# Will this change to a Trainium2 kernel pass its check?

The kernel runs 3 model parts in a row (whispd, granmoe, helium) on the 8 cores of one Trainium2 chip. It is written with Tile and Bass and kept as a source tree under src/, which a build step joins into one file. The check builds it, runs it in the instruction-level simulator with the race detector on, and compares the outputs with a reference. The source before the change passes.

## The change

~~~diff
--- a/src/schedule.py
+++ b/src/schedule.py
@@ -47,16 +47,18 @@
     norms.first_gains(k)
     norms.turn_in(k)
     cross_kv.product_keys(k, 0, index)
+    consts.around_values(k)
+    cross_kv.product_values(k, 0, index)
+    cross_kv.values_copied(k, 0)
     qkv.seed(k)
     biases.keys(k)
-    consts.around_values(k)
     biases.keys_kept(k)
     cross_kv.keys_copied(k, 0)
-    cross_kv.product_values(k, 0, index)
-    cross_kv.values_copied(k, 0)
     qkv.queries(k, index)
     qkv.keys(k, index)
+    biases.values(k)
     qkv.values(k, index)
+    warm.spin(k, 4, bank=7)
     self_attn.scores(k)
     self_attn.maxima(k)
     cross_kv.turned(k, 1, index)
@@ -64,7 +66,7 @@
     consts.below_keys(k, 0, 4)
     warm.spin(k, 6, bank=0)
     self_attn.rows(k)
-    biases.values(k)
+    biases.values_kept(k)
     self_attn.shift(k)
     warm.spin(k, 5, bank=0)
     self_attn.mix(k)
--- a/src/whispd/biases.py
+++ b/src/whispd/biases.py
@@ -20,8 +20,9 @@
     for n, first in enumerate((B_CV, B_V)):
         last = row(k.pe, bank[:, 192 * n : 192 * n + 192], t.ones[0:1, 0:128], t.rows[0:1, first : first + 192], opens=n == 0)
     last.then_inc(k.sem("bias.pe"), 1)
+def values_kept(k):
     wait(k, k.dve, ("bias.pe", 2))
-    k.dve.tensor_copy(out=t.v_bias[:].rearrange("p n v -> p (n v)"), in_=bank[:, 0:384]).then_inc(k.sem("bias.dve"), 1)
+    k.dve.tensor_copy(out=k.t.v_bias[:].rearrange("p n v -> p (n v)"), in_=k.ps[1][:, 0:384]).then_inc(k.sem("bias.dve"), 1)
 def keys_out(k, out, bank, n, width, sem):
     t, dve = k.t, k.dve
     both = bank[0:E, 0 : 2 * width].rearrange("e (h r) -> e h r", h=2)
~~~

## Review

The change moves value products earlier, splits biases.values and adds a warm.spin on bank 7. What order do the calls in src/schedule.py have around the changed lines?

~~~text
$ cat -n src/schedule.py | sed -n '1,80p'
1	from src import pace
2	from src.common import consts, exchange, stream, tables, vectors, warm
3	from src.common.order import wait
4	from src.granmoe import combine, experts, fold
5	from src.granmoe import loads as granmoe_loads
6	from src.granmoe import tokens as granmoe_tokens
7	from src.helium import attend, cache, output
8	from src.helium import loads as helium_loads
9	from src.helium import qkv as helium_qkv
10	from src.helium import tokens as helium_tokens
11	from src.whispd import biases, cross_attn, cross_kv, cross_q, handover, loads, mlp, norms, out_proj, qkv, self_attn
12	NORM = 32
13	def emit(k):
14	    every = loads.weights(k) + granmoe_loads.weights(k) + helium_loads.weights(k)
15	    pace.set(every)
16	    index = {load.name: i for i, load in enumerate(every)}
17	    enter(k, every)
18	    whispd(k, index)
19	    granmoe(k, index)
20	    helium(k, index)
21	    settle(k)
22	def enter(k, every):
23	    for name in ("gain", "keys"):
24	        vectors.fetch(k, k.act, name, loads.group(k, name))
25	    stream.issue(k, every)
26	    tables.logs(k)
27	    k.locate()
28	    wait(k, k.pe, ("consts.warm", 1))
29	    warm.spin(k, 32, bank=3, on=k.t.turn_all)
30	    vectors.fetch(k, k.pool, "values", loads.group(k, "values"))
31	    consts.emit(k)
32	    vectors.fetch(k, k.pool, "out", loads.below_x(k))
33	    exchange.meet(k)
34	    for name in ("cross", "mlp"):
35	        vectors.fetch(k, k.pool, name, loads.group(k, name))
36	def whispd(k, index):
37	    self_attention(k, index)
38	    cross_attention(k, index)
39	    feed_forward(k, index)
40	def self_attention(k, index):
41	    t = k.t
42	    wait(k, k.pe, ("consts.pool", 1), ("consts.dve", 2))
43	    norms.statistics(k, index)
44	    norms.normalize(k)
45	    cross_kv.turned(k, 0, index)
46	    cross_kv.lifted(k, 0)
47	    norms.first_gains(k)
48	    norms.turn_in(k)
49	    cross_kv.product_keys(k, 0, index)
50	    qkv.seed(k)
51	    biases.keys(k)
52	    consts.around_values(k)
53	    biases.keys_kept(k)
54	    cross_kv.keys_copied(k, 0)
55	    cross_kv.product_values(k, 0, index)
56	    cross_kv.values_copied(k, 0)
57	    qkv.queries(k, index)
58	    qkv.keys(k, index)
59	    qkv.values(k, index)
60	    self_attn.scores(k)
61	    self_attn.maxima(k)
62	    cross_kv.turned(k, 1, index)
63	    cross_kv.lifted(k, 1)
64	    consts.below_keys(k, 0, 4)
65	    warm.spin(k, 6, bank=0)
66	    self_attn.rows(k)
67	    biases.values(k)
68	    self_attn.shift(k)
69	    warm.spin(k, 5, bank=0)
70	    self_attn.mix(k)
71	    cross_kv.product_keys(k, 1, index)
72	    warm.spin(k, 8, bank=3)
73	    self_attn.turned(k)
74	    cross_kv.keys_copied(k, 1)
75	    out_proj.gather(k, "heads", t.mix_t, t.mix_all, ("self.dve", 7))
76	    source_tiles(k, index)
77	    out_proj.project(k, "heads", index, "wo", t.mix_all)
78	def source_tiles(k, index):
79	    for i in range(1, 6):
80	        if i < 5:
~~~

The change splits biases.values at the wait on bias.pe. Which bank, semaphores and engines do the functions of src/whispd/biases.py use?

~~~text
$ cat -n src/whispd/biases.py | sed -n '1,60p'
1	from src.common.kinds import ADD
2	from src.common.matmul import row
3	from src.common.order import wait
4	from src.whispd.config import B_CK, B_CV, B_K, B_V, E
5	def keys(k):
6	    t, bank = k.t, k.ps[5]
7	    for n, first in enumerate((B_CK, B_K)):
8	        for h in range(3):
9	            at, column = E if h == 1 else 0, 3 * n + h
10	            last = row(k.pe, bank[at : at + E, column : column + 1], t.rows[0:1, first + h * E : first + h * E + E], t.ones[0:1, 0:1], opens=column < 2)
11	    last.then_inc(k.sem("bias.pe"), 1)
12	def keys_kept(k):
13	    wait(k, k.dve, ("bias.pe", 1))
14	    by_head = k.ps[5][:, 0:6].rearrange("e (n h) -> e n h", n=2)
15	    for some, heads in ((slice(0, E), slice(0, 3, 2)), (slice(E, 2 * E), slice(1, 2))):
16	        k.dve.tensor_copy(out=k.t.k_bias[some, :, heads], in_=by_head[some, :, heads]).then_inc(k.sem("bias.dve"), 1)
17	def values(k):
18	    t, bank = k.t, k.ps[1]
19	    wait(k, k.pe, ("vec.values", 32))
20	    for n, first in enumerate((B_CV, B_V)):
21	        last = row(k.pe, bank[:, 192 * n : 192 * n + 192], t.ones[0:1, 0:128], t.rows[0:1, first : first + 192], opens=n == 0)
22	    last.then_inc(k.sem("bias.pe"), 1)
23	    wait(k, k.dve, ("bias.pe", 2))
24	    k.dve.tensor_copy(out=t.v_bias[:].rearrange("p n v -> p (n v)"), in_=bank[:, 0:384]).then_inc(k.sem("bias.dve"), 1)
25	def keys_out(k, out, bank, n, width, sem):
26	    t, dve = k.t, k.dve
27	    both = bank[0:E, 0 : 2 * width].rearrange("e (h r) -> e h r", h=2)
28	    wide = t.k_bias[0:E, n, 0:3:2].rearrange("e (h o) -> e h o", o=1).broadcast_to([E, 2, width])
29	    dve.tensor_tensor(out=out[:, 0:3:2, :], in0=both, in1=wide, op=ADD).then_inc(sem, 1)
30	    dve.tensor_scalar(out=out[:, 1, :], in0=bank[E : 2 * E, 0:width], scalar1=t.k_bias[E : 2 * E, n, 1:2], scalar2=None, op0=ADD).then_inc(sem, 1)
~~~

biases.values writes PSUM bank 1 columns 0 to 383 and the copy waits for bias.pe 2; other schedule lines now lie between them. Open hazards: bank 1 reuse, bias.dve counts, bank 7 in warm.spin, consts.around_values order. Which banks and waits does cross_kv use?

~~~text
$ cat -n src/whispd/cross_kv.py | sed -n '1,80p'
1	from src.common import exchange
2	from src.common.matmul import chain
3	from src.common.order import wait
4	from src.common.stream import need
5	from src.common.transpose import turn
6	from src.whispd import biases
7	from src.whispd.config import E, HEADS, WIDE
8	from src.whispd.qkv import pair_and_third
9	OWN = 6
10	PIECES = ((0, 2, 0), (2, 4, 1), (4, 5, 1), (5, 6, 1))
11	ARRIVED = [2 * exchange.ACROSS * sum(n == m for _, _, m in PIECES) for n in (0, 1)]
12	KEYS = (6, 0, 6, 5, 6, 5)
13	VALUES = (0, 2, 3, 2, 3, 2)
14	def values(t, i):
15	    return t.values_c[:, i, 0 : HEADS * WIDE].rearrange("p (h e) -> p h e", h=HEADS)
16	def turned(k, i, index):
17	    t = k.t
18	    need(k, k.pe, index, f"mem.{(0, 1, 1, 3, 3, 3)[i]}")
19	    wait(k, k.pe, ("kv.mem_t", i))
20	    turn(k.pe, [(k.pb[7][:, c * 128 : c * 128 + 128], t.mem[:, i, c:768:6]) for c in range(6)], t.ident).then_inc(k.sem("kv.turned"), 1)
21	def lifted(k, i):
22	    t = k.t
23	    wait(k, k.act, ("kv.turned", i + 1), ("kv.pv", max(i - 1, 0)))
24	    k.act.copy(out=t.mem_t[:, i % 2], in_=k.pb[7][:, 0:768].rearrange("p (c r) -> p c r", c=6)).then_inc(k.sem("kv.mem_t"), 1)
25	def product_keys(k, i, index):
26	    t, ps, mem_t = k.t, k.ps[KEYS[i]], k.t.mem_t[:, i % 2]
27	    if i == 0:
28	        need(k, k.pe, index, "wck.0")
29	    wait(k, k.pe, ("kv.keys", max(2 * i - 2, 0)), ("kv.mem_t", i + 1))
30	    for n, (out, cols) in enumerate(pair_and_third(ps, 128)):
31	        last = chain(k.pe, out, [(t.wck[:, c, cols], mem_t[:, c, :]) for c in range(6)], opens=n == 0)
32	    last.then_inc(k.sem("kv.pk"), 1)
33	def product_values(k, i, index):
34	    t, mem_t = k.t, k.t.mem_t[:, i % 2]
35	    if i == 0:
36	        need(k, k.pe, index, "wcv.0")
37	    wait(k, k.pe, ("kv.vals", max(i - 1, 0)), ("kv.mem_t", i + 1))
38	    chain(k.pe, k.ps[VALUES[i]][:, 0:192], [(mem_t[:, c, :], t.wcv[:, c, :]) for c in range(6)], opens=True).then_inc(k.sem("kv.pv"), 1)
39	def keys_copied(k, i):
40	    wait(k, k.dve, ("kv.pk", i + 1), ("bias.dve", 2))
41	    biases.keys_out(k, k.t.keys_c[0:E, i], k.ps[KEYS[i]], 0, 128, k.sem("kv.keys"))
42	def values_copied(k, i):
43	    wait(k, k.act, ("kv.pv", i + 1), *((("consts.dve", 3),) if i == 0 else ()))
44	    by_head = k.ps[VALUES[i]][:, 0:192].rearrange("r (h e) -> r h e", h=HEADS)
45	    k.act.copy(out=values(k.t, i)[:, :, 0:E], in_=by_head).then_inc(k.sem("kv.vals"), 1)
46	def piece(k, n):
47	    t, (lo, hi, count) = k.t, PIECES[n]
48	    wait(k, k.pool, ("kv.keys", 2 * hi), ("kv.vals", hi))
49	    flat = lambda ap: ap.rearrange("p i h e -> p (i h e)")
50	    exchange.across_halves(k, f"kv.in{count}", [
51	        (flat(t.keys_c[0:E, OWN + lo : OWN + hi]), flat(t.keys_c[0:E, lo:hi])),
52	        tuple(t.values_c[:, a + lo : a + hi].rearrange("p i w -> p (i w)") for a in (OWN, 0)),
53	    ])
~~~

biases.values writes PSUM bank 1 columns 0 to 383; its rows now come ahead of qkv.values, while its copy stays behind self_attn.rows. Which banks, waits and increments does src/whispd/qkv.py hold in seed, queries, keys and values?

~~~text
$ cat -n src/whispd/qkv.py | sed -n '1,80p'
1	from src.common.kinds import ds
2	from src.common.matmul import chain, row
3	from src.common.order import wait
4	from src.common.prenorm import ORDER, ready
5	from src.common.stream import need
6	from src.whispd import biases
7	from src.whispd.config import B_Q, E, ROWS
8	def pair_and_third(bank, n):
9	    return ((bank[:, 0:n], slice(0, 2 * E)), (bank[0:E, n : 2 * n], slice(2 * E, 3 * E)))
10	def seed(k):
11	    wait(k, k.pe, ("vec.keys", 48))
12	    for i, (out, cols) in enumerate(pair_and_third(k.ps[4], ROWS)):
13	        row(k.pe, out, k.t.rows[0:1, B_Q + cols.start : B_Q + cols.stop], k.t.ones[0:1, 0:ROWS], opens=i == 0)
14	def queries(k, index):
15	    t, act, bank = k.t, k.sem("qkv.act"), k.ps[4]
16	    need(k, k.pe, index, "wq.0")
17	    mine = ds(k.at.pe_rows, ROWS)
18	    for out, cols in pair_and_third(bank, ROWS):
19	        for c in ORDER:
20	            if cols.start == 0:
21	                ready(k, k.pe, "ln_a", c)
22	            last = chain(k.pe, out, [(t.wq[:, c, cols], t.h_t[:, c, mine])])
23	    last.then_inc(k.sem("qkv.pe"), 1)
24	    k.act.wait_ge(k.sem("qkv.pe"), 1)
25	    k.act.copy(out=t.queries[0:E, 0:3:2, :], in_=bank[0:E, 0 : 2 * ROWS].rearrange("e (h q) -> e h q", h=2)).then_inc(act, 1)
26	    k.act.copy(out=t.queries[0:E, 1, :], in_=bank[E : 2 * E, 0:ROWS]).then_inc(act, 1)
27	def keys(k, index):
28	    t, pe = k.t, k.pe
29	    need(k, pe, index, "wk.0")
30	    for i, (out, cols) in enumerate(pair_and_third(k.ps[2], 2 * ROWS)):
31	        last = chain(pe, out, [(t.wk[:, c, cols], t.h_t[:, c, :]) for c in range(6)], opens=i == 0)
32	    last.then_inc(k.sem("qkv.pe"), 1)
33	    wait(k, k.dve, ("qkv.pe", 2), ("bias.dve", 2))
34	    biases.keys_out(k, t.keys[0:E], k.ps[2], 1, 2 * ROWS, k.sem("qkv.dve"))
35	def values(k, index):
36	    t, pe, bank = k.t, k.pe, k.ps[3]
37	    need(k, pe, index, "wv.0")
38	    for j in range(2):
39	        last = chain(pe, bank[0:ROWS, j * 192 : j * 192 + 192], [(t.h_t[:, c, j * 96 : j * 96 + 96], t.wv[:, c, :]) for c in range(6)], opens=j == 0)
40	    last.then_inc(k.sem("qkv.pe"), 1)
41	    k.act.wait_ge(k.sem("qkv.pe"), 3)
42	    k.act.copy(out=t.values[:, :, :, 0:E], in_=bank[0:ROWS, 0:384].rearrange("r (j h e) -> r j h e", j=2, h=3)).then_inc(k.sem("qkv.act"), 1)
~~~

The lines of src/whispd/biases.py show bank 1 written by the PE and copied by the DVE. Which banks, waits and increments does src/whispd/self_attn.py hold in scores, maxima, rows, shift and mix?

~~~text
$ cat -n src/whispd/self_attn.py | sed -n '1,80p'
1	from src.common import softmax
2	from src.common.kinds import ds
3	from src.common.matmul import chain
4	from src.common.order import wait
5	from src.common.transpose import turn
6	from src.whispd.config import E, HEADS, ROWS, SCALE, WIDE
7	SHIFTED = (4, 2)
8	def scores(k):
9	    t, ps, pe = k.t, k.ps, k.pe
10	    ident = t.ident[0:ROWS, 0:ROWS]
11	    wait(k, pe, ("consts.pool", 3), ("consts.dve", 3), ("qkv.act", 2), ("qkv.dve", 2))
12	    for bank, heads in ((4, (0, 1)), (2, (2,))):
13	        n = len(heads)
14	        wide = t.mask[:, ds(k.at.pe_mask, 192)].rearrange("q (o r) -> q o r", o=1).broadcast_to([ROWS, n, 192])
15	        chain(pe, ps[bank][0:ROWS, 0 : n * 192].rearrange("q (h r) -> q h r", h=n), [(ident, wide)], opens=True)
16	        for i, h in enumerate(heads):
17	            last = chain(pe, ps[bank][0:ROWS, i * 192 : i * 192 + 192], [(t.queries[:, h, :], t.keys[:, h, :])])
18	        last.then_inc(k.sem("self.pe"), 1)
19	def maxima(k):
20	    t, ps = k.t, k.ps
21	    done, dve = k.sem("self.pe"), k.sem("self.dve")
22	    k.dve.wait_ge(done, 1)
23	    softmax.negated_max(k.dve, t.neg[:, 0:2], ps[4][0:ROWS, 0:384].rearrange("q (h r) -> q h r", h=2)).then_inc(dve, 1)
24	    k.dve.wait_ge(done, 2)
25	    softmax.negated_max(k.dve, t.neg[:, 2:3], ps[2][0:ROWS, 0:192]).then_inc(dve, 1)
26	def rows(k):
27	    t, ps, pe = k.t, k.ps, k.pe
28	    done = k.sem("self.pe")
29	    wait(k, pe, ("self.dve", 2))
30	    for h in range(HEADS):
31	        last = softmax.max_row(pe, ps[5][E : E + 1, h * 96 : h * 96 + 96], t.neg[:, h : h + 1], t.ident)
32	    last.then_inc(done, 1)
33	    k.act.wait_ge(done, 3)
34	    k.act.copy(out=t.queries[E : E + 1], in_=ps[5][E : E + 1, 0:288].rearrange("e (h q) -> e h q", h=3)).then_inc(k.sem("self.act"), 1)
35	def shift(k):
36	    t, ps, pe = k.t, k.ps, k.pe
37	    done = k.sem("self.pe")
38	    strip = t.mask_t[:].rearrange("r j q -> r (j q)")
39	    for j, bank in enumerate(SHIFTED):
40	        hidden = strip[:, ds(k.at.pe_mask + 96 * j, 96)].rearrange("r (o q) -> r o q", o=1).broadcast_to([ROWS, HEADS, 96])
41	        chain(pe, ps[bank][0:ROWS, 0:288].rearrange("r (h q) -> r h q", h=3), [(t.ident[0:ROWS, 0:ROWS], hidden)], opens=True)
42	    wait(k, pe, ("self.act", 1))
43	    for j, bank in enumerate(SHIFTED):
44	        for h in range(HEADS):
45	            last = chain(pe, ps[bank][0:ROWS, h * 96 : h * 96 + 96], [(t.keys[:, h, j * 96 : j * 96 + 96], t.queries[:, h, :])])
46	        last.then_inc(done, 1)
47	        k.act.wait_ge(done, 4 + j)
48	        softmax.weights(k.act, t.probs[:, j, :], ps[bank][0:ROWS, 0:288], SCALE).then_inc(k.sem("self.act"), 1)
49	def mix(k):
50	    t, ps, pe = k.t, k.ps, k.pe
51	    done = k.sem("self.pe")
52	    wait(k, pe, ("qkv.act", 3))
53	    for j in range(2):
54	        wait(k, pe, ("self.act", 2 + j))
55	        for h in range(HEADS):
56	            last = chain(pe, ps[5][0:ROWS, h * WIDE : h * WIDE + WIDE], [(t.probs[:, j, h * 96 : h * 96 + 96], t.values[:, j, h, :])], opens=j == 0 and h == 0)
57	    last.then_inc(done, 1)
58	    wait(k, k.dve, ("self.pe", 6), ("bias.dve", 3))
59	    mixed = ps[5][0:ROWS, 0 : HEADS * WIDE].rearrange("q (h e) -> q h e", h=HEADS)
60	    softmax.divide(k.dve, t.mixed[:].rearrange("q (h e) -> q h e", h=HEADS), mixed, t.inverse[:], k.sem("self.dve"), 2, t.v_bias[0:ROWS, 1, :])
61	def turned(k):
62	    t, done = k.t, k.sem("self.pe")
63	    wait(k, k.pe, ("self.dve", 6))
64	    turn(k.pe, [(k.pb[4][0:32, j * 96 : j * 96 + 96], t.mixed[:, j:192:6]) for j in range(6)], t.ident).then_inc(done, 1)
65	    k.dve.wait_ge(done, 7)
66	    k.dve.tensor_copy(out=t.mix_t[:], in_=k.pb[4][0:32, 0:576]).then_inc(k.sem("self.dve"), 1)
~~~

The change adds warm.spin with count 4 on bank 7, a bank that the printed schedule lines do not pass to spin elsewhere. What does warm.spin write, and what does it wait for?

~~~text
$ cat -n src/common/warm.py | sed -n '1,40p'
1	def spin(k, count, bank=7, on=None):
2	    on = k.t.ident if on is None else on
3	    for _ in range(count):
4	        k.pe.matmul(k.ps[bank][:, 0:128], lhsT=on[:], rhs=on[:], start=True, stop=True, skip_group_check=True)
~~~

The change moves consts.around_values two places earlier, ahead of qkv.seed and biases.keys. Which engines, semaphores and tiles does src/common/consts.py use there and in below_keys?

~~~text
$ cat -n src/common/consts.py | sed -n '1,80p'
1	from src.common.kinds import ADD, FREE, GE, NE
2	from src.common.order import wait
3	HIDDEN = -float(2**100)
4	def emit(k):
5	    t, dve, pool, d = k.t, k.dve, k.pool, k.sem("consts.dve")
6	    dve.memset(t.turn_all[:], 1.0).then_inc(k.sem("consts.warm"), 1)
7	    dve.memset(t.ident[:], 0.0)
8	    dve.memset(t.seat[0:96], 0.0)
9	    dve.memset(t.seat[96:97], 1.0)
10	    dve.memset(t.mask[:, 0:192], 0.0)
11	    dve.memset(t.mask[:, 192:288], HIDDEN)
12	    dve.memset(t.mask_t[:, 0:2, :], 0.0)
13	    dve.memset(t.mask_t[:, 2, :], HIDDEN).then_inc(d, 1)
14	    dve.memset(t.ones_col[:], 1.0)
15	    dve.memset(t.quarter[:], 0.25)
16	    for tensor, value in ((t.keys, 1.0), (t.queries, 0.0), (t.queries_c, 0.0)):
17	        dve.memset(tensor[64:128], value)
18	    dve.memset(t.ones[:], 1.0).then_inc(d, 1)
19	    wait(k, pool, ("consts.dve", 1))
20	    selects = ((t.ident[:], NE, 1, 128), (t.mask[:, 96:192], GE, 1, 96), (t.mask_t[:, 1, :], GE, -1, 96), (t.seat[0:96], NE, 1, 96))
21	    for step, (out, op, sign, n) in enumerate(selects):
22	        wait(k, pool, ("consts.pool", step))
23	        fill = 1.0 if op == NE else HIDDEN
24	        pool.affine_select(out=out, in_=out, compare_op=op, fill=fill, base=0, pattern=[[-sign, n]], channel_multiplier=sign).then_inc(k.sem("consts.pool"), 1)
25	def around_values(k):
26	    k.dve.memset(k.t.values[:, :, :, 64], 1.0)
27	    k.dve.memset(k.t.values_c[:, 0:6, 64:208], 1.0).then_inc(k.sem("consts.dve"), 1)
28	def below_keys(k, lo, hi):
29	    k.dve.memset(k.t.keys_c[64:128, lo:hi], 1.0).then_inc(k.sem("consts.below"), hi - lo)
30	def emit_folds(k):
31	    t, dve, d = k.t, k.dve, k.sem("consts.dve")
32	    with k.nc.allow_low_precision(reason="sums of one 1 and zeros"):
33	        for out, rows, n in ((t.fold24, 96, 24), (t.fold16, 128, 16), (t.fold3, 24, 3)):
34	            copies = t.ident[0:rows, 0:rows].rearrange("r (c i) -> r i c", i=n)
35	            dve.tensor_reduce(out=out[:], in_=copies, axis=FREE, op=ADD).then_inc(d, 1)
36	        dve.tensor_tensor(out=t.batch[:], in0=t.ident[0:64, 0:24], in1=t.ident[0:64, 32:56], op=ADD).then_inc(d, 1)
37	    wait(k, dve, ("consts.dve", 7))
38	    dve.memset(t.strip[:], 0.0).then_inc(d, 1)
39	    wait(k, dve, ("consts.dve", 8))
40	    dve.tensor_copy(out=t.strip[:, 168:192], in_=t.ident[0:24, 0:24]).then_inc(d, 1)
~~~

biases.py increments bias.pe and bias.dve; the split moves the PE rows earlier, while the copy with its bias.dve increment keeps its place in the DVE work. Which lines of src/ wait for or increment bias.pe and bias.dve, or use v_bias and k_bias?

~~~text
$ grep -rnE 'bias\.(pe|dve)|v_bias|k_bias' src
src/whispd/cross_attn.py:98:    bias, at = t.v_bias[0:ROWS, 0, :], 0
src/whispd/cross_kv.py:40:    wait(k, k.dve, ("kv.pk", i + 1), ("bias.dve", 2))
src/whispd/biases.py:11:    last.then_inc(k.sem("bias.pe"), 1)
src/whispd/biases.py:13:    wait(k, k.dve, ("bias.pe", 1))
src/whispd/biases.py:16:        k.dve.tensor_copy(out=k.t.k_bias[some, :, heads], in_=by_head[some, :, heads]).then_inc(k.sem("bias.dve"), 1)
src/whispd/biases.py:22:    last.then_inc(k.sem("bias.pe"), 1)
src/whispd/biases.py:23:    wait(k, k.dve, ("bias.pe", 2))
src/whispd/biases.py:24:    k.dve.tensor_copy(out=t.v_bias[:].rearrange("p n v -> p (n v)"), in_=bank[:, 0:384]).then_inc(k.sem("bias.dve"), 1)
src/whispd/biases.py:28:    wide = t.k_bias[0:E, n, 0:3:2].rearrange("e (h o) -> e h o", o=1).broadcast_to([E, 2, width])
src/whispd/biases.py:30:    dve.tensor_scalar(out=out[:, 1, :], in0=bank[E : 2 * E, 0:width], scalar1=t.k_bias[E : 2 * E, n, 1:2], scalar2=None, op0=ADD).then_inc(sem, 1)
src/whispd/plan.py:21:    ("k_bias", [128, 2, 3], F32),
src/whispd/plan.py:22:    ("v_bias", [128, 2, 192], BF16),
src/whispd/self_attn.py:58:    wait(k, k.dve, ("self.pe", 6), ("bias.dve", 3))
src/whispd/self_attn.py:60:    softmax.divide(k.dve, t.mixed[:].rearrange("q (h e) -> q h e", h=HEADS), mixed, t.inverse[:], k.sem("self.dve"), 2, t.v_bias[0:ROWS, 1, :])
src/whispd/out_proj.py:11:    wait(k, k.pe, ("vec.out", 32), ("consts.pool", 4), ("bias.dve", 3), ("kv.keys", 4))
src/whispd/qkv.py:33:    wait(k, k.dve, ("qkv.pe", 2), ("bias.dve", 2))
~~~

product_values now waits through need for wcv.0 ahead of qkv.seed. How does src/common/stream.py order the loads, and can a load wait for work behind the PE's new position?

~~~text
$ cat -n src/common/stream.py | sed -n '1,80p'
1	RING = 8
2	class Load:
3	    def __init__(self, name, dst, src, after=(), ahead=RING):
4	        self.name, self.dst, self.src, self.after, self.ahead, self.even = name, dst, src, after, ahead, ahead
5	def slot(k, i):
6	    return k.sem(f"stream.{i % RING}")
7	def complete(k, engine, i):
8	    engine.wait_ge(slot(k, i), 16 * (i // RING + 1))
9	def issue(k, loads, first=0, end=None):
10	    for i, load in list(enumerate(loads))[first:end]:
11	        if load.even < load.ahead:
12	            before = i - load.even
13	            k.sp.wait_op(slot(k, before), _even_only(k, 16 * (before // RING + 1)), "sem-ge")
14	        for name, count in load.after:
15	            k.sp.wait_ge(k.sem(name), count)
16	        for before in sorted({i - load.ahead, i - RING}):
17	            if before >= 0:
18	                complete(k, k.sp, before)
19	        k.sp.dma_start(out=load.dst, in_=load.src).then_inc(slot(k, i), 16)
20	def _even_only(k, count):
21	    if not hasattr(k, "sp_counts"):
22	        k.sp_counts, k.sp_rank = {}, k.sp.partition_id()
23	    if count not in k.sp_counts:
24	        k.sp_counts[count] = k.sp.snap(count - k.sp_rank % 2 * count)
25	    return k.sp_counts[count]
26	def need(k, engine, index, name):
27	    complete(k, engine, index[name])
~~~

stream.issue holds SP for after conditions and for slots eight loads back, so a load could block wcv.0. What does src/whispd/loads.py place ahead of wcv.0, and which transfers form groups keys and values?

~~~text
$ cat -n src/whispd/loads.py | sed -n '1,80p'
1	from src.common.stream import Load
2	from src.common.vectors import as_row, by_partition
3	from src.whispd import config as c
4	GAINS = {"g_a": c.GAIN_A, "b_a": c.BIAS_A, "g_c": c.GAIN_C, "b_c": c.BIAS_C, "g_m": c.GAIN_M, "b_m": c.BIAS_M}
5	ROWS = {"b_q": c.B_Q, "b_k": c.B_K, "b_v": c.B_V, "b_ck": c.B_CK, "b_cv": c.B_CV, "b_cq": c.B_CQ, "b_co": c.B_CO, "b_up": c.B_UP, "b_down": c.B_DOWN}
6	def vector(k, name):
7	    src = k.ins["whispd_" + name]
8	    if name in GAINS:
9	        return k.t.gains_in[:, GAINS[name] : GAINS[name] + 6], by_partition(src[:], 6)
10	    return k.t.rows[0:1, ROWS[name] : ROWS[name] + src.shape[0]], as_row(src[:])
11	GROUPS = {
12	    "gain": ("g_a", "b_a"),
13	    "keys": ("b_q", "b_ck", "b_k"),
14	    "values": ("b_cv", "b_v"),
15	    "cross": ("g_c", "b_c", "b_cq"),
16	    "mlp": ("b_co", "g_m", "b_m", "b_up", "b_down"),
17	}
18	def group(k, name):
19	    return [vector(k, v) for v in GROUPS[name]]
20	def below_x(k):
21	    return [(k.t.x[96:97, i, :], as_row(k.ins["whispd_b_o"][:])) for i in range(2)]
22	def _rows(k, dst, name, pieces=1):
23	    w, src, n = getattr(k.t, dst), k.ins["whispd_" + name].rearrange("(p c) n -> p c n", c=6), 6 // pieces
24	    return [Load(f"{dst}.{i}", w[:, n * i : n * i + n, :], src[:, n * i : n * i + n, :]) for i in range(pieces)]
25	def weights(k):
26	    mem = k.ins["whispd_mem"].rearrange("(p i) d -> p i d", p=128)
27	    mem = [Load(f"mem.{a}", k.t.mem[:, a:b, :], mem[:, a:b, :]) for a, b in ((0, 1), (1, 3), (3, 6))]
28	    down = k.ins["whispd_w_down"].rearrange("(m p) n -> p m n", p=128)
29	    down = [Load(f"wdown.{m}", k.t.wdown[:, m, :], down[:, m, :]) for m in range(6)]
30	    return [
31	        Load("x", k.t.x[0:96], k.ins["whispd_x"].rearrange("(p r) d -> r p d", p=2)),
32	        mem[0],
33	        *_rows(k, "wck", "w_ck"),
34	        *_rows(k, "wcv", "w_cv"),
35	        *_rows(k, "wq", "w_q"),
36	        *_rows(k, "wk", "w_k"),
37	        *_rows(k, "wv", "w_v"),
38	        mem[1],
39	        mem[2],
40	        *_rows(k, "wo", "w_o", 6),
41	        *_rows(k, "wcq", "w_cq"),
42	        *_rows(k, "wco", "w_co", 6),
43	        *_rows(k, "wup", "w_up", 6),
44	        *down,
45	    ]
~~~

out_proj.py line 11 waits for bias.dve 3, so it likely guards bank 1 after values_kept. Which banks does src/whispd/out_proj.py write, and is every write behind that wait?

~~~text
$ cat -n src/whispd/out_proj.py | sed -n '1,50p'
1	from src.common import exchange
2	from src.common.kinds import ds
3	from src.common.matmul import chain, row
4	from src.common.order import wait
5	from src.common.stream import need
6	from src.whispd.config import B_CO, ROWS
7	HALVES = ((0, 0, 512), (1, 512, 768))
8	COPY = {"heads": 1, "heads2": 2}
9	def seed_x(k, index):
10	    need(k, k.pe, index, "x")
11	    wait(k, k.pe, ("vec.out", 32), ("consts.pool", 4), ("bias.dve", 3), ("kv.keys", 4))
12	    x = k.t.x[:].rearrange("q p d -> q (p d)")
13	    for bank, lo, hi in HALVES:
14	        chain(k.pe, k.ps[bank][0:ROWS, 0 : hi - lo], [(k.t.seat[:], x[:, ds(k.at.pe_half + lo, hi - lo)])], opens=True)
15	def seed_bias(k):
16	    wait(k, k.pe, ("vec.mlp", 80), ("ln_c.dve", 5), ("ln_c.act", 3))
17	    for bank, lo, hi in HALVES:
18	        row(k.pe, k.ps[bank][0:ROWS, 0 : hi - lo], k.t.ones[0:1, 0:96], k.t.rows[0:1, B_CO + lo : B_CO + hi])
19	def gather(k, name, src, out, after):
20	    wait(k, k.pool, after, ("consts.pool", 4))
21	    exchange.within_half(k, name, lambda g, member: (out[32 * g : 32 * g + 32].rearrange("p j q -> p (j q)"), src[:]), COPY[name])
22	def project(k, name, index, weights, mixed):
23	    w = getattr(k.t, weights)
24	    for i in range(6):
25	        need(k, k.pe, index, f"{weights}.{i}")
26	    exchange.landed(k, k.pe, name, exchange.SENT)
27	    wait(k, k.pe, ("own", COPY[name]))
28	    for bank, lo, hi in HALVES:
29	        chain(k.pe, k.ps[bank][0:ROWS, 0 : hi - lo], [(mixed[:, j, :], w[:, j, lo:hi]) for j in range(6)]).then_inc(k.sem(name + ".pe"), 1)
30	def residual(k, name):
31	    return [(k.ps[bank][0:ROWS, 0 : hi - lo], lo, [(name + ".pe", bank + 1)]) for bank, lo, hi in HALVES]
~~~

wcv.0 stands fourth in src/whispd/loads.py, after x, mem.0 and wck.0. Does src/pace.py hang any of these first loads, or wq.0, wk.0 and wv.0, on work that now follows on the PE?

~~~text
$ cat -n src/pace.py | sed -n '1,30p'
1	from src.common.stream import RING
2	STEPS = (
3	    ("wco.0", 6, ()),
4	    ("wup.5", 8, (("kv.vals", 6),)),
5	    ("wd0.2", 8, (("cross.mix_t", 2),)),
6	    ("wd1.1", 8, (("mlp.part", 2),)),
7	    ("wd1.3", 8, (("hand.t", 2),)),
8	)
9	EVEN = ("wd0.1", 7)
10	def set(loads):
11	    steps, ahead, even = {name: (n, after) for name, n, after in STEPS}, loads[0].ahead, RING
12	    for load in loads:
13	        ahead, after = steps.pop(load.name, (ahead, ()))
14	        even = EVEN[1] if load.name == EVEN[0] else even
15	        load.ahead, load.even, load.after = ahead, min(ahead, even), (*after, *load.after)
16	    assert not steps, steps
~~~

seed_x writes bank 1 behind bias.dve 3, and pace.py starts its steps at wco.0. The lines read leave no hazard firing. Does the changed kernel pass the check?

## Verdict

1. Change: product_values(0) precedes qkv.seed and biases.keys on the PE; the value bias rows precede qkv.values; four spins hit bank 7. Act and DVE keep their order: no Act call passes Act work and no DVE call passes DVE work.
2. Deadlock: product_values(0) waits for wcv.0, the fourth load in loads.py; pace.py starts its steps at wco.0. Its kv.mem_t 1 wait was already met in product_keys(0). The rows wait for vec.values 32, two transfers, fetched by pool before consts.emit and exchange.meet. values_copied waits for consts.dve 3, from around_values, ahead of keys_kept on DVE. No cycle appears.
3. Bank 1, weightiest: formerly rows and copy were adjacent. Now values, spin 7, scores, turned(1), spin 0 and self_attn.rows intervene, using banks 3, 7, 4, 2, 7, 0 and 5. The copy still waits for bias.pe 2; mix and seed_x wait for bias.dve 3.
4. Bank 7: lifted(0) reads it; kv.mem_t 1 in product_keys(0) precedes the spin. turned(1) follows on the PE and turns over the spun columns.
5. Bank 0: the later spin follows the scores wait for qkv.act 2, and Act runs values_copied(0), which reads bank 0, before the copies of qkv.queries.
6. Counts: bias.pe 1 and 2 both come from the PE in order, so an at-least wait for 1 is sound; bias.dve stays 2, then 3.
7. Biases: seed keeps vec.keys 48 ahead of biases.keys. Likely passes.

Forecast: passes.

## The check

~~~text
tile_stack_whispd_granmoe_helium.py: 47 modules, 1776 lines
Relative error of output 0 in the simulator: 4.685e-03
Relative error of output 1 in the simulator: 5.387e-03
Relative error of output 2 in the simulator: 6.358e-03
1 passed
~~~

## What the pass rests on

The changed kernel passed. Its new spin sits directly behind qkv.values, where bank 7 has no pending reader, while bank 3 is still to be read by Act behind qkv.pe 3. Which lines of lib/concourse name the race detector's errors?

~~~text
$ grep -rnE 'RaceCondition|SemaphoreRace|race_detector|detect_race' lib/concourse
(library or docs, not printed)
~~~

qkv.act would be the tie between Act's copy of bank 3 and later PE work. Which lines of the whole of src/ increment or wait for qkv.act and qkv.pe?

~~~text
$ grep -rnE 'qkv\.(act|pe)"' src
src/whispd/self_attn.py:11:    wait(k, pe, ("consts.pool", 3), ("consts.dve", 3), ("qkv.act", 2), ("qkv.dve", 2))
src/whispd/self_attn.py:52:    wait(k, pe, ("qkv.act", 3))
src/whispd/qkv.py:15:    t, act, bank = k.t, k.sem("qkv.act"), k.ps[4]
src/whispd/qkv.py:23:    last.then_inc(k.sem("qkv.pe"), 1)
src/whispd/qkv.py:24:    k.act.wait_ge(k.sem("qkv.pe"), 1)
src/whispd/qkv.py:32:    last.then_inc(k.sem("qkv.pe"), 1)
src/whispd/qkv.py:33:    wait(k, k.dve, ("qkv.pe", 2), ("bias.dve", 2))
src/whispd/qkv.py:40:    last.then_inc(k.sem("qkv.pe"), 1)
src/whispd/qkv.py:41:    k.act.wait_ge(k.sem("qkv.pe"), 3)
src/whispd/qkv.py:42:    k.act.copy(out=t.values[:, :, :, 0:E], in_=bank[0:ROWS, 0:384].rearrange("r (j h e) -> r j h e", j=2, h=3)).then_inc(k.sem("qkv.act"), 1)
~~~

In src/, qkv.act 3 is waited for only in mix, far behind the spin. In lib/concourse, race_detector.pyi lines 41 to 53 name RaceCondition and a separate PSUM bank conflict class. What does each class describe for a PE write against an Act read?

~~~text
$ cat -n lib/concourse/race_detector.pyi | sed -n '1,75p'
(library or docs, not printed)
~~~

race_detector.pyi lines 44 to 49 say that two engines on one PSUM bank and quadrant with no order are a conflict, a subclass of RaceCondition. The added spin is safe through its bank: bank 7 was read by lifted(0), already waited for through kv.mem_t 1. Does the detector report the same spin on bank 3, whose Act copy is pending?

The choice of bank 7 keeps the four added matmuls off every bank with a pending reader: product_keys(0) waits for kv.mem_t 1, so Act has finished reading bank 7. Bank 3 holds the self-attention values just written by qkv.values; Act copies its first 96 rows and 384 columns after qkv.pe 3, and the PE waits for qkv.act 3 only in mix. On bank 3 the spin writes columns 0 to 127 with nothing ordering it against that copy, so the race detector should stop the run.

~~~diff
--- a/src/schedule.py
+++ b/src/schedule.py
@@ -58,7 +58,7 @@
     qkv.keys(k, index)
     biases.values(k)
     qkv.values(k, index)
-    warm.spin(k, 4, bank=7)
+    warm.spin(k, 4, bank=3)
     self_attn.scores(k)
     self_attn.maxima(k)
     cross_kv.turned(k, 1, index)
~~~

Data race: the build should succeed, then the race detector should raise RaceCondition or its subclass PsumBankConflict between a PE matmul of warm.py line 4 and the Act copy of qkv.py line 42 in bank 3.

~~~text
tile_stack_whispd_granmoe_helium.py: 47 modules, 1776 lines
E   concourse.bass_interp.WorkerRaceCondition: Worker process crashed during simulation: 1 (exit code 1), 2 (exit code 1), 3 (exit code 1), 4 (exit code 1), 5 (exit code 1), 6 (exit code 1), 7 (exit code 1), 8 (exit code 1)
E   Worker 1 raised bass_rust.PsumBankConflict: PSUM bank conflict (core 0): Activation READ(banks) and the earlier PE WRITE(banks) both use PSUM bank 3, partitions 0-31, and nothing orders them: the earlier instruction is PE instruction #121 and engine Activation is only synchronized with PE instructions through #117. Two engines may not access one 2048-byte PSUM bank within the same 32-partition quadrant at the same time, reads included and whether or not their bytes overlap (here partitions 0-127 on PE and 0-95 on Activation): the bank is one single-ported RAM per partition and the hardware does not arbitrate. On trn2 the NEFF runs to completion and NRT reports TRAINIUM_NC_ERROR_TYPE_PSUM_COLLISION (NRT_EXEC_COMPLETED_WITH_ERR, code 1004), a colliding read can return corrupted data and a colliding Activation or DVE write is mostly dropped; measured for every pairing of a PE write, an Activation read or write and a DVE read or write in one block, clean across quadrants and across banks. Order the two with a semaphore wait, or put them on different banks. (neuron-cc's scheduler fenc
E   Prior Instruction I-819 :  PE Matmult out=[dt.float32@banks_set+1536:[[4096, 128], [1, 128]]] in=[dt.bfloat16@timed_kernel/ident_94_set:[[128, 128], [1, 128]], dt.bfloat16@timed_kernel/ident_94_set:[[128, 128], [1, 128]]] start_tensor_calc=True stop_tensor_calc=True tile_size=(128, 128) tile_position=(0, 0)  layer=timed_kernel
E   Current Instruction I-815 : ACT TensorCopy wait:S[qkv.pe]>=3 out=[dt.bfloat16@timed_kernel/values_134_set:[[390, 96], [65, 6], [1, 64]]] in=[dt.float32@banks_set+1536:[[4096, 96], [1, 384]]]  update:S[qkv.act]++1 layer=timed_kernel
E   Prior WRITE AP: PhysicalAccessPattern(ap=[[4096, 128], [1, 128]], offset=1536, dtype=dt.float32, dynamic_ap_info=None, memref='banks', memsetref='banks_set', shape_register=None, bass_ap=None)
E   Current READ AP: PhysicalAccessPattern(ap=[[4096, 96], [1, 384]], offset=1536, dtype=dt.float32, dynamic_ap_info=None, memref='banks', memsetref='banks_set', shape_register=None, bass_ap=None)
E   Prior Instruction Traceback:
E     File "test_sim_stack_whispd_granmoe_helium.py", line 1161, in test_tile_stack_whispd_granmoe_helium
E       _rtest()
E     File "test_sim_stack_whispd_granmoe_helium.py", line 867, in test_tile_stack_whispd_granmoe_helium
E       _ret = tile_stack_whispd_granmoe_helium_kernel(tc, ins, outs)
E     File "src/main.py:24, in tile_stack_whispd_granmoe_helium_kernel
E       schedule__emit(k)
E     File "src/schedule.py:18, in schedule__emit
E       schedule__whispd(k, index)
E     File "src/schedule.py:37, in schedule__whispd
E       schedule__self_attention(k, index)
E     File "src/schedule.py:61, in schedule__self_attention
E       common_warm__spin(k, 4, bank=3)
E     File "src/common/warm.py:4, in common_warm__spin
E       k.pe.matmul(k.ps[bank][:, 0:128], lhsT=on[:], rhs=on[:], start=True, stop=True, skip_group_check=True)
E   Current Instruction Traceback:
E     File "test_sim_stack_whispd_granmoe_helium.py", line 1161, in test_tile_stack_whispd_granmoe_helium
E       _rtest()
E     File "test_sim_stack_whispd_granmoe_helium.py", line 867, in test_tile_stack_whispd_granmoe_helium
E       _ret = tile_stack_whispd_granmoe_helium_kernel(tc, ins, outs)
E     File "src/main.py:24, in tile_stack_whispd_granmoe_helium_kernel
E       schedule__emit(k)
E     File "src/schedule.py:18, in schedule__emit
E       schedule__whispd(k, index)
E     File "src/schedule.py:37, in schedule__whispd
E       schedule__self_attention(k, index)
E     File "src/schedule.py:60, in schedule__self_attention
E       whispd_qkv__values(k, index)
E     File "src/whispd/qkv.py:42, in whispd_qkv__values
E       k.act.copy(out=t.values[:, :, :, 0:whispd_config__E], in_=bank[0:whispd_config__ROWS, 0:384].rearrange("r (j h e) -> r j h e", j=2, h=3)).then_inc(k.sem("qkv.act"), 1)
E   (The other workers' errors are in this exception's `raised`, and on stderr.)
1 failed
~~~

## Why

The added spin in src/schedule.py passes on bank 7: lifted(0) copies that bank into mem_t on Act and increments kv.mem_t, and product_keys(0) makes the PE wait for kv.mem_t 1 before the spin. With only the bank changed to 3, the run raised PsumBankConflict: the spin's matmul and Act's copy in src/whispd/qkv.py line 42 use bank 3 with nothing ordering them, since the PE waits for qkv.act 3 only later, in mix. The runs do not isolate the longer hold on bank 1 or the earlier product_values(0). In these runs a PE write following an Act copy of the same bank in the schedule held where a PE wait already covered that copy, and failed where the copy was still unordered against it.

Read before the verdict: src/schedule.py:1-80, src/whispd/biases.py:1-60, src/whispd/cross_kv.py:1-80, src/whispd/qkv.py:1-80, src/whispd/self_attn.py:1-80, src/common/warm.py:1-40, src/common/consts.py:1-80, src/common/stream.py:1-80, src/whispd/loads.py:1-80, src/whispd/out_proj.py:1-50, src/pace.py:1-30.
